# Will this change to a Trainium2 kernel pass its check?

The kernel runs 3 model parts in a row (gemma, jetmoe, whisper) on the 8 cores of one Trainium2 chip. It is written with Tile and Bass and kept as a source tree under src/, which a build step joins into one file. The check builds it, runs it in the instruction-level simulator with the race detector on, and compares the outputs with a reference. The source before the change passes.

## The change

~~~diff
--- a/src/common/ring.py
+++ b/src/common/ring.py
@@ -12,8 +12,8 @@
         self.n, self.pieces, self.slots = n, list(pieces), {}
         self.parts = [1] * len(self.pieces)
         self.used = {}
-    def feed(self, name, numbers, after=None, parts=1):
-        sync = self.nc.sync
+    def feed(self, name, numbers, after=None, parts=1, in_flight=None):
+        sync, issued = self.nc.sync, []
         with section(self.tc, name, after) as done:
             done(self.issued, 1, *(self.slots[slot] for slot in sorted({i % self.n for i in numbers})))
             sync.sem_inc(self.issued, 1)
@@ -24,12 +24,17 @@
                 dst, self.parts[i], width = self._place(i, shape), parts, shape[-1] // parts
                 for n in range(parts):
                     at = (slice(None),) * len(shape) + (ts(n, width),)
+                    if in_flight is not None and len(issued) >= in_flight:
+                        sync.wait_ge(*issued[-in_flight])
                     sync.dma_start(out=dst[at], in_=src[at]).then_inc(self.fed[i % self.n], 16)
+                    issued.append((self.fed[i % self.n], self._landed(i) - 16 * (parts - 1 - n)))
     def _place(self, i, shape):
         dst = self.slots[i % self.n][:, 0 : prod(shape)]
         return dst.rearrange("p (a d) -> p a d", a=shape[0]) if len(shape) == 2 else dst
     def wait(self, engine, i):
-        engine.wait_ge(self.fed[i % self.n], 16 * sum(self.parts[i % self.n : i + 1 : self.n]))
+        engine.wait_ge(self.fed[i % self.n], self._landed(i))
+    def _landed(self, i):
+        return 16 * sum(self.parts[i % self.n : i + 1 : self.n])
     def piece(self, i):
         self.used[i % self.n] = self.slots[i % self.n]
         return self.slots[i % self.n]
--- a/src/jetmoe/body.py
+++ b/src/jetmoe/body.py
@@ -23,7 +23,7 @@
 def preload(k, function):
     k.nc.scalar.preload_act_table(dict(silu=AF.Silu)[function])
 STAGES = dict(
-    preload=preload, resume=lambda k: k.resume(), squares=sum_squares, transpose=transpose_tile, gather=gather_tile, take=evacuate_tile, half=evacuate_half,
+    preload=preload, squares=sum_squares, transpose=transpose_tile, gather=gather_tile, take=evacuate_tile, half=evacuate_half,
     norms=norm_scales, prepare_scales=slot_scales_prepare, gathered=evacuate_gathered,
     products=shared_products, activate=shared_activate, turn=shared_turn, load_slots=load_slots_in_use,
 )
@@ -32,7 +32,7 @@
         "squares:0 transpose:0 gather:0 take:0",
         "transpose:1 gather:1 half:1:0:act half:1:1:dve squares:1 preload:silu",
         "products:0",
-        """norms:0:2 products:1 activate:0 activate:1 resume squares:2 transpose:2 gather:2 take:2 norms:2:3 turn:0
+        """norms:0:2 products:1 activate:0 activate:1 squares:2 transpose:2 gather:2 take:2 norms:2:3 turn:0
         products:2 activate:2 turn:1""",
     )
     play(k, order[step], STAGES)
--- a/src/jetmoe/layer.py
+++ b/src/jetmoe/layer.py
@@ -12,7 +12,6 @@
         super().__init__(program, "jetmoe", out, REGIONS, BANKS)
         self.x, self.x_rows, self.x_own = None, x_rows, None
         self.ws = {}
-        self.resume = None
         self.beside = []
         self.p = Pipeline(self)
         self.ring = Ring(program, RING, weight_pieces(self.ins))
--- a/src/schedule.py
+++ b/src/schedule.py
@@ -66,9 +66,6 @@
             run(routing, 1)
     return between
 def beside_output(gemma, moe, routing):
-    def resume():
-        feed(moe, (9, 11, 12), after=gemma.ex_out.release(gemma.rows_out[NT - 1]))
-    moe.resume = resume
     def between(t):
         if t == 0:
             load_shared(moe, 0)
@@ -81,7 +78,7 @@
         elif t == NT - 1:
             gemma.free("hid")
             gemma.own_tile()
-            feed(moe, (3,), after=gemma.ex_out.release(gemma.parts[1]), parts=BESIDE)
+            feed(moe, (3, 9, 11, 12), after=gemma.ex_out.release(gemma.parts[1]), parts=BESIDE, in_flight=3)
             moe.x = gemma.next
             moe.x_own = gemma.own
             moe.input_tiles()
~~~

## Review

The change drops resume, moves pieces 9, 11 and 12 into the feed of piece 3 and adds waits between parts of one feed. Which files and lines of src/ name feed, Ring and the fed semaphores?

~~~text
$ grep -rnE 'feed\(|Ring\(|\.fed|\.issued|resume|ring\.|BESIDE|RING\b' src
src/jetmoe/body.py:26:    preload=preload, resume=lambda k: k.resume(), squares=sum_squares, transpose=transpose_tile, gather=gather_tile, take=evacuate_tile, half=evacuate_half,
src/jetmoe/body.py:35:        """norms:0:2 products:1 activate:0 activate:1 resume squares:2 transpose:2 gather:2 take:2 norms:2:3 turn:0
src/jetmoe/body.py:69:        done(p.tile3, 4, *used, k.hid, *k.bank, *k.ring.read())
src/jetmoe/body.py:81:        done(p.summed, TB, k.hid, *summing, *k.ring.read())
src/jetmoe/body.py:83:    last = [n for n in range(first, end) if not k.ring.has_later(2 * N_PIECES + n)]
src/jetmoe/body.py:85:        done(p.spent, count + 1, k.ring.slots[(2 * N_PIECES + n) % k.ring.n])
src/jetmoe/body.py:103:        k.nc.gpsimd.wait_ge(k.ring.freed, SEND_BEHIND)
src/jetmoe/body.py:154:    k.free(*(f"slot{i}" for i in range(k.ring.n)))
src/jetmoe/config.py:22:RING = 14
src/jetmoe/layer.py:6:    AHEAD, BATCHES, CAP, D, DSL, FSJ, FSL, HIDDEN, IN_SBUF, LAST, ND, NF, N_GROUPS, OWN, PIECE, RING, T, TB, TURNS, batch_width,
src/jetmoe/layer.py:15:        self.resume = None
src/jetmoe/layer.py:18:        self.ring = Ring(program, RING, weight_pieces(self.ins))
src/jetmoe/layer.py:22:        self.ring.slots |= {i: self.tile(f"slot{i}", f"ring{i}", [P, PIECE]) for i in numbers}
src/schedule.py:18:BESIDE = 8
src/schedule.py:30:        feed(moe, range(4, 9))
src/schedule.py:41:        feed(moe, (10,), [10, *range(moe.ring.n, len(moe.ring.pieces))])
src/schedule.py:55:def feed(moe, slots, pieces=None, **how):
src/schedule.py:57:    moe.ring.feed(f"ring{slots[0]}", pieces or slots, **how)
src/schedule.py:63:            feed(moe, (0,))
src/schedule.py:69:    def resume():
src/schedule.py:70:        feed(moe, (9, 11, 12), after=gemma.ex_out.release(gemma.rows_out[NT - 1]))
src/schedule.py:71:    moe.resume = resume
src/schedule.py:75:            feed(moe, (1, 2))
src/schedule.py:79:            feed(moe, (13,), parts=BESIDE)
src/schedule.py:84:            feed(moe, (3,), after=gemma.ex_out.release(gemma.parts[1]), parts=BESIDE)
src/common/ring.py:11:        self.fed, self.freed, self.issued = sems.ring("fed", n), sems.get("freed"), sems.get("issued")
src/common/ring.py:15:    def feed(self, name, numbers, after=None, parts=1):
src/common/ring.py:18:            done(self.issued, 1, *(self.slots[slot] for slot in sorted({i % self.n for i in numbers})))
src/common/ring.py:19:            sync.sem_inc(self.issued, 1)
src/common/ring.py:27:                    sync.dma_start(out=dst[at], in_=src[at]).then_inc(self.fed[i % self.n], 16)
src/common/ring.py:32:        engine.wait_ge(self.fed[i % self.n], 16 * sum(self.parts[i % self.n : i + 1 : self.n]))
src/common/ring.py:64:        self.left = [prod(ring.pieces[first + n].shape) // block for n in range(pieces)]
src/common/ring.py:68:            self.ring.wait(self.engine, self.first + self.waited)
src/common/ring.py:70:        return self.ring.piece(self.first + n)
src/common/ring.py:74:            sems = [*sems, self.ring.freed]
src/common/ring.py:75:            if self.spent is not None and not self.ring.has_later(self.first + n):
src/common/exchange.py:4:RING = 40
src/common/exchange.py:7:    n = sends + lanes if program.exchanges else RING
src/common/exchange.py:8:    assert sends + lanes <= RING
~~~

The grep listed every feed: slots 4 to 8, 10, 0, 1 and 2, 13, then 3, and the late 9, 11, 12, all in src/schedule.py, with Ring in src/common/ring.py. How does Ring choose slots, parts and thresholds?

~~~text
$ cat -n src/common/ring.py | sed -n '1,80p'
1	from math import prod
2	from typing import NamedTuple
3	from src.common.hw import ts
4	from src.common.sync import section
5	class Piece(NamedTuple):
6	    src: object
7	    shape: tuple
8	class Ring:
9	    def __init__(self, program, n, pieces):
10	        self.tc, self.nc, sems = program.tc, program.nc, program.sems
11	        self.fed, self.freed, self.issued = sems.ring("fed", n), sems.get("freed"), sems.get("issued")
12	        self.n, self.pieces, self.slots = n, list(pieces), {}
13	        self.parts = [1] * len(self.pieces)
14	        self.used = {}
15	    def feed(self, name, numbers, after=None, parts=1):
16	        sync = self.nc.sync
17	        with section(self.tc, name, after) as done:
18	            done(self.issued, 1, *(self.slots[slot] for slot in sorted({i % self.n for i in numbers})))
19	            sync.sem_inc(self.issued, 1)
20	            for i in numbers:
21	                if i >= self.n:
22	                    sync.wait_ge(self.freed, i - self.n + 1)
23	                src, shape = self.pieces[i]
24	                dst, self.parts[i], width = self._place(i, shape), parts, shape[-1] // parts
25	                for n in range(parts):
26	                    at = (slice(None),) * len(shape) + (ts(n, width),)
27	                    sync.dma_start(out=dst[at], in_=src[at]).then_inc(self.fed[i % self.n], 16)
28	    def _place(self, i, shape):
29	        dst = self.slots[i % self.n][:, 0 : prod(shape)]
30	        return dst.rearrange("p (a d) -> p a d", a=shape[0]) if len(shape) == 2 else dst
31	    def wait(self, engine, i):
32	        engine.wait_ge(self.fed[i % self.n], 16 * sum(self.parts[i % self.n : i + 1 : self.n]))
33	    def piece(self, i):
34	        self.used[i % self.n] = self.slots[i % self.n]
35	        return self.slots[i % self.n]
36	    def read(self):
37	        used, self.used = list(self.used.values()), {}
38	        return used
39	    def has_later(self, i):
40	        return i + self.n < len(self.pieces)
41	    def last_pieces(self):
42	        return [i for i in range(len(self.pieces)) if not self.has_later(i)]
43	class Sums:
44	    def __init__(self, banks, spans, width, stride):
45	        self.banks, self.spans, self.width, self.stride = banks, spans, width, stride
46	    def find(self, n):
47	        return next((b, n - first) for b, (first, count) in enumerate(self.spans) if first <= n < first + count)
48	    def opens(self, n):
49	        return self.find(n)[1] == 0
50	    def completes(self, n):
51	        b, place = self.find(n)
52	        return place == self.spans[b][1] - 1
53	    def __getitem__(self, n):
54	        b, place = self.find(n)
55	        return self.banks[b][:, place * self.stride : place * self.stride + self.width]
56	    def all_of(self, b):
57	        columns = self.banks[b][:, 0 : self.spans[b][1] * self.stride]
58	        return columns.rearrange("p (a s) -> p a s", s=self.stride)[:, :, 0 : self.width]
59	def spans(count, per_bank):
60	    return [(first, min(per_bank, count - first)) for first in range(0, count, per_bank)]
61	class Reader:
62	    def __init__(self, ring, engine, signal, first, pieces, block, spent=None):
63	        self.ring, self.engine, self.signal, self.first, self.spent = ring, engine, signal, first, spent
64	        self.left = [prod(ring.pieces[first + n].shape) // block for n in range(pieces)]
65	        self.waited = 0
66	    def piece(self, n):
67	        while self.waited <= n:
68	            self.ring.wait(self.engine, self.first + self.waited)
69	            self.waited += 1
70	        return self.ring.piece(self.first + n)
71	    def took(self, n, instruction, *sems):
72	        self.left[n] -= 1
73	        if self.left[n] == 0:
74	            sems = [*sems, self.ring.freed]
75	            if self.spent is not None and not self.ring.has_later(self.first + n):
76	                sems.append(self.spent)
77	        self.signal(instruction, *sems)
~~~

Ring.feed puts every part's DMA on the sync engine with 16 increments on fed[i % n], and the new partial threshold can lie below the total of a piece; resume fed 9, 11 and 12 only after rows_out[NT - 1]. Hazards: slots 9, 11, 12 over live gemma memory; a partial count that another part reaches; the sync engine blocking; a changed parts total. What follows in between(t), and which frees precede the feed?

~~~text
$ cat -n src/schedule.py | sed -n '68,110p'
68	def beside_output(gemma, moe, routing):
69	    def resume():
70	        feed(moe, (9, 11, 12), after=gemma.ex_out.release(gemma.rows_out[NT - 1]))
71	    moe.resume = resume
72	    def between(t):
73	        if t == 0:
74	            load_shared(moe, 0)
75	            feed(moe, (1, 2))
76	            run(routing, 1)
77	        elif t == 1:
78	            gemma.free("got0")
79	            feed(moe, (13,), parts=BESIDE)
80	            run(routing)
81	        elif t == NT - 1:
82	            gemma.free("hid")
83	            gemma.own_tile()
84	            feed(moe, (3,), after=gemma.ex_out.release(gemma.parts[1]), parts=BESIDE)
85	            moe.x = gemma.next
86	            moe.x_own = gemma.own
87	            moe.input_tiles()
88	            gemma.spare = spare_columns(moe)
89	        elif t == NT + 1:
90	            gemma.free("got1", "got2", "got3", "parts")
91	            jetmoe_body.connect_hidden(moe)
92	        if t >= NT - 1:
93	            jetmoe_body.early_tiles(moe, t - NT + 1)
94	    return between
~~~

The lines showed hid freed before the feed of piece 3 at t equal to NT - 1, while got1, got2, got3 and parts are freed later at NT + 1. In which file are the ring regions of slots 3, 9, 11 and 12 defined?

~~~text
$ grep -rnE 'ring\{|ring[0-9]+|REGIONS|"hid"|"got|rows_out|"parts"|"late"|"rows"|"moe_slots"' src
src/jetmoe/body.py:95:    with section(k.tc, "rows") as done:
src/jetmoe/layer.py:9:from src.jetmoe.plan import BANKS, REGIONS
src/jetmoe/layer.py:12:        super().__init__(program, "jetmoe", out, REGIONS, BANKS)
src/jetmoe/layer.py:22:        self.ring.slots |= {i: self.tile(f"slot{i}", f"ring{i}", [P, PIECE]) for i in numbers}
src/jetmoe/layer.py:57:        self.hid = self.tile("hid", "hid", [P, NF, CAP])
src/jetmoe/layer.py:70:        super().__init__(k.sems, *names, **dict.fromkeys(("full", "cut", "turned", "rows"), N_GROUPS))
src/jetmoe/overflow.py:52:        wd=tile("wd", [P, NF, CHUNK]), sg=tile("sg", [P, P], F32), rows=tile("rows", [P, CHUNK], F32), gates=tile("gates", [P, E]),
src/jetmoe/overflow.py:90:    k.nc.vector.tensor_scalar(s["rows"], ps, s["weight"], None, ALU.mult)
src/jetmoe/overflow.py:91:    k.nc.sync.dma_start(out=out, in_=s["rows"])
src/jetmoe/plan.py:3:REGIONS = dict(
src/whisper/layer.py:5:from src.whisper.plan import BANKS, REGIONS
src/whisper/layer.py:8:        super().__init__(program, "whisper", out, REGIONS, BANKS)
src/whisper/mlp.py:23:    k.hid = tile("tokens", "hid", [P, NM, T])
src/whisper/plan.py:2:REGIONS = dict(
src/schedule.py:36:        gemma.free("late", "rows", "sums", "pair", "x1_own", "next")
src/schedule.py:57:    moe.ring.feed(f"ring{slots[0]}", pieces or slots, **how)
src/schedule.py:70:        feed(moe, (9, 11, 12), after=gemma.ex_out.release(gemma.rows_out[NT - 1]))
src/schedule.py:78:            gemma.free("got0")
src/schedule.py:82:            gemma.free("hid")
src/schedule.py:90:            gemma.free("got1", "got2", "got3", "parts")
src/gemma/down.py:14:    k.g_m2 = one_plus(k, "late", "g_m2", k.g_m2_raw[:], [P, COLS])
src/gemma/down.py:38:        out=k.rows_out[t][:], in0=k.y2[:], in1=k.y2[:], scale=1.0 / D, scalar=0.0, op0=ALU.mult, op1=ALU.add,
src/gemma/down.py:50:    scaled_sum(nc, k.rows_out[t][:], k.y2[:], r[:, 5:6], k.x1_own[:, t, :])
src/gemma/down.py:51:    hand_over_blocks(k.ex_out, k.next[t][:], k.rows_out[t][:])
src/gemma/down.py:52:    k.stream.store((k.own_rows[ts(t, P), :], k.rows_out[t][:]))
src/gemma/layer.py:5:from src.gemma.plan import BANKS, REGIONS
src/gemma/layer.py:8:        super().__init__(program, "gemma", out, REGIONS, BANKS)
src/gemma/layer.py:25:        self.g_m2_raw = tile("rows", "g_m2_raw", [P, COLS])
src/gemma/layer.py:64:        self.junk = tile("late", "junk", [P, COLS])
src/gemma/layer.py:70:        self.row, self.rows = tile("mid", "row", [P, P], F32), tile("mid", "rows", [P, P], F32)
src/gemma/layer.py:73:        self.r = [tile("late", f"r{t}", [P, 9], F32) for t in range(NT)]
src/gemma/layer.py:74:        self.x1 = tile("late", "x1", [P, NT, COLS])
src/gemma/layer.py:85:        regions = [["hid"] * NG] * (NT - 1) + [["hid_last", "hid_last", "hid_end"]]
src/gemma/layer.py:91:        self.got = [tile(f"got{t}", f"got{t}", [P, N_CORES, COLS]) for t in range(NT)]
src/gemma/layer.py:92:        self.parts = [tile("parts", f"part{h}", [P, D // 2]) for h in range(2)]
src/gemma/layer.py:95:        self.rows_out = [tile("rows", f"row_out{t}", [P, COLS]) for t in range(NT)]
src/gemma/layer.py:96:        token = tile("rows", "token", [P, OWN], F32)
src/gemma/layer.py:100:        self.same = tile("rows", "same", [P, N_CORES, OWN], F32)
src/gemma/plan.py:2:REGIONS = dict(
src/gemma/plan.py:23:    **{f"got{t}": area("F G", at, 4608) for t, at in enumerate((18432, 9216, 4608, 0))},
~~~

Regions come from src/jetmoe/plan.py, src/gemma/plan.py and src/whisper/plan.py; rows_out lies in rows, freed at line 36 of src/schedule.py. At which offsets does src/jetmoe/plan.py place slots 3, 9, 11 and 12?

~~~text
$ cat -n src/jetmoe/plan.py | sed -n '1,70p'
1	from src.common.arena import SLOT, area
2	from src.common.hw import ACT, DVE
3	REGIONS = dict(
4	    gates=area("A", 4416, 160),
5	    small=area("H1", 0, 2 * SLOT),
6	    ws=area("D2", SLOT, 5632),
7	    ws_first=area("H2", 18688, 5632),
8	    hT=area("D0 D1", 20992, 5376),
9	    last=area("C", 2 * SLOT, 1088),
10	    more=area("C", 17536, 448),
11	    xT=area("D0 D1", 26368, 8192),
12	    hsT=area("F", 13824, 4608),
13	    hsT_last=area("D0 D1", 34560, 1536),
14	    s_send=area("D2", 2 * SLOT, 2048),
15	    hs_all=area("F", 0, 11264),
16	    next=area("F", 11264, 2560),
17	    s_recv=area("H2", 0, 4096),
18	    y_recv=area("A B", 0, 5120),
19	    y_recv_last=area("A B", 5120, 3072),
20	    near=area("E", 0, 8704),
21	    own=area("H2", 19520, 2560),
22	    own_last=area("H2", 22720, 1536),
23	    sg=area("H2", 4736, 14784),
24	    hid=area("D0 D1", 26368, 7392),
25	    yw=area("D2", SLOT, SLOT),
26	    y_send=area("D0 D1", 20992, 5120),
27	    y_send_last=area("F G", 24576, 3072),
28	    slot0=area("H1", 2 * SLOT, SLOT),
29	    slot1=area("C", 0, SLOT),
30	    slot2=area("C", SLOT, SLOT),
31	    slot3=area("D0", 0, SLOT),
32	    slot4=area("D3", 0, SLOT),
33	    slot5=area("D3", SLOT, SLOT),
34	    slot6=area("H0", 0, SLOT),
35	    slot7=area("H0", SLOT, SLOT),
36	    slot8=area("H0", 2 * SLOT, SLOT),
37	    slot9=area("D2", 0, SLOT),
38	    slot10=area("D2", SLOT, SLOT),
39	    slot11=area("E", 0, SLOT),
40	    slot12=area("D0", SLOT, SLOT),
41	    slot13=area("G", 0, SLOT),
42	    dense=area("C"),
43	)
44	BANKS = dict(route=6, weigh=7)
45	DOWN_BANKS = ((0, 3), (3, 3), (6, 2), (8, 2), (10, 3), (13, 3))
46	CUT_BANKS = ({DVE: 0, ACT: 1}, {DVE: 2, ACT: 3}, {DVE: 4}, {ACT: 5})
47	TURN_BANKS = ((6, 7), (0, 1), (2, 3), (4, 5))
48	SUM_BANKS = ({DVE: 2, ACT: 3}, {DVE: 6, ACT: 7}, {ACT: 0}, {ACT: 1})
49	LAST_BANKS = (4, 5)
50	LATE_BANKS = (0, 1)
51	LATE, KEPT = ("own", "small", "y_recv_last", "y_send_last"), ("near", "next", "own_last")
~~~

The regions of the first model lie in src/gemma/plan.py, where got0 to got3 were printed as areas in F G. At which offsets lie its regions, above all rows, late, parts, hid, hid_last, hid_end and next?

~~~text
$ cat -n src/gemma/plan.py | sed -n '1,60p'
1	from src.common.arena import SLOT, area
2	REGIONS = dict(
3	    late=area("A", 0, 4416),
4	    rows=area("B"),
5	    mid=area("C"),
6	    x=area("D0"),
7	    xT=area("D1"),
8	    w_in=area("D2"),
9	    mix=area("D3"),
10	    wo=area("E"),
11	    h2=area("F"),
12	    wr=area("G"),
13	    w0=area("H0"),
14	    w1=area("H1"),
15	    w2=area("H2"),
16	    **{f"w_down{q}": area("D0 D1 D2", 10368 * q, 10368) for q in range(4)},
17	    x1_own=area("D2", 13824, 2304),
18	    hid=area("E", 0, 6912),
19	    hid_last=area("D3", 16384, 1536),
20	    hid_end=area("E", SLOT, 768),
21	    sums=area("C", 2 * SLOT, 1152),
22	    pair=area("H2", 0, 2304),
23	    **{f"got{t}": area("F G", at, 4608) for t, at in enumerate((18432, 9216, 4608, 0))},
24	    parts=area("F G", 13824, 4608),
25	    own=area("D0 D1", 16384, 4608),
26	    next=area("H2", 2304, 16384),
27	)
28	BANKS = dict(
29	    xT=(0, 1, 6), rot=7, k=2, v=3, q=(4, 5), scores=6, pT=1, mix=7,
30	    gain_a=3, row=(5, 1, 1, 1), y=(2, 3), sum_y=0, x1T=0, r2=6,
31	    gate=(4, 2), up=(5, 3),
32	    gate_pipe=(0, 2, 4), up_pipe=(1, 3, 5),
33	    y2=(0, 1, 2, 3, 4, 5), sum_y2=7,
34	)
~~~

Slot 3 is D0 from 0, slot 12 D0 from SLOT, slot 9 D2 from 0, slot 11 E from 0; gemma's w_down0 to w_down3 span D0 D1 D2 and its hid lies in E, own in D0 D1, x1_own in D2. Who frees w_down in src/gemma/layer.py?

~~~text
$ cat -n src/gemma/layer.py | sed -n '60,125p'
60	            }
61	            for i in range(2)
62	        ]
63	        self.yg = [tile("w2", f"yg{t}", [P, COLS], F32) for t in range(NT)]
64	        self.junk = tile("late", "junk", [P, COLS])
65	        self.junk_x = tile("w2", "junk_x", [P, D])
66	        for name in ("sx", "sx_eps", "ra"):
67	            setattr(self, name, tile("mid", name, [P, NT], F32))
68	    def mlp_tiles(self):
69	        tile = self.tile
70	        self.row, self.rows = tile("mid", "row", [P, P], F32), tile("mid", "rows", [P, P], F32)
71	        self.shares = [tile("mid", f"shares{t}", [P, N_CORES, 1], F32) for t in range(NT)]
72	        self.added = [tile("mid", f"added{t}", [P, N_CORES + 1], F32) for t in range(NT)]
73	        self.r = [tile("late", f"r{t}", [P, 9], F32) for t in range(NT)]
74	        self.x1 = tile("late", "x1", [P, NT, COLS])
75	        self.x1T = [(tile("mid", f"x1T{t}", [P, 2, P]), tile("mid", f"x1r{t}", [16, 2, P])) for t in range(NT)]
76	        self.r2 = tile("mid", "r2", [P, NT, P], F32)
77	        self.diag = tile("mid", "diag", [P, 2, P])
78	        gate = tile("mid", "gate", [P, 3, P], F32)
79	        self.gu = [
80	            {"gate": gate, "gelu": tile("mid", f"gelu{i}", [P, 3, P]), "up": tile("mid", f"up{i}", [P, 3, P])}
81	            for i in range(2)
82	        ]
83	    def hidden_tiles(self):
84	        self.free("wo")
85	        regions = [["hid"] * NG] * (NT - 1) + [["hid_last", "hid_last", "hid_end"]]
86	        self.hid = {(t, g): self.tile(regions[t][g], f"hid{t}{g}", [P, 3, P]) for t in range(NT) for g in range(NG)}
87	    def output_tiles(self):
88	        self.free("h2", "w2", "wr", "mid")
89	        tile = self.tile
90	        self.x1_own = tile("x1_own", "x1_own", [P, NT, COLS])
91	        self.got = [tile(f"got{t}", f"got{t}", [P, N_CORES, COLS]) for t in range(NT)]
92	        self.parts = [tile("parts", f"part{h}", [P, D // 2]) for h in range(2)]
93	        self.y2, self.pair = tile("sums", "y2", [P, COLS], F32), tile("pair", "pair", [P, 2, COLS], F32)
94	        self.next = [tile("next", f"next{t}", [P, NEXT]) for t in range(NT)]
95	        self.rows_out = [tile("rows", f"row_out{t}", [P, COLS]) for t in range(NT)]
96	        token = tile("rows", "token", [P, OWN], F32)
97	        self.nc.vector.tensor_reduce(
98	            out=token[:], in_=self.c.ident32[:].rearrange("p (c i) -> p i c", i=OWN), axis=AX, op=ALU.add
99	        )
100	        self.same = tile("rows", "same", [P, N_CORES, OWN], F32)
101	        every = token[:].rearrange("p (c i) -> p c i", c=1).to_broadcast([P, N_CORES, OWN])
102	        take(self.nc, DVE, self.same[:], every)
103	    def own_tile(self):
104	        self.free(*(f"w_down{q}" for q in range(4)), "hid_last", "hid_end")
105	        self.own = self.tile("own", "own", [P, D])
106	        self.nc.gpsimd.memset(self.own[:], 0.0)
~~~

Line 104 of src/gemma/layer.py, in own_tile, frees w_down0 to w_down3, hid_last and hid_end. The sizes stay unknown, and both plans import area and SLOT from src/common/arena. What are SLOT, the parts A to H and the offset rules there?

~~~text
$ cat -n src/common/arena.py | sed -n '1,80p'
1	from math import prod
2	from src.common.hw import BANK, BF16, BYTES, F32
3	SBUF_BYTES = 212832
4	GRAIN = 32
5	SLOT = 8192
6	AREAS = dict(
7	    constants=2080,
8	    A=4576,
9	    B=3840,
10	    C=17984,
11	    D0=18432,
12	    D1=18432,
13	    D2=18432,
14	    D3=18432,
15	    E=9216,
16	    F=18432,
17	    G=9216,
18	    H0=24576,
19	    H1=24576,
20	    H2=24576,
21	)
22	def area(names, at=0, size=None):
23	    order, names = list(AREAS), names.split()
24	    first = order.index(names[0])
25	    assert order[first : first + len(names)] == names, names
26	    whole = sum(AREAS[name] for name in names)
27	    size = whole - at if size is None else size
28	    assert at + size <= whole, (names, at, size)
29	    return sum(AREAS[name] for name in order[:first]) + at, size
30	assert sum(AREAS.values()) <= SBUF_BYTES
31	class Arena:
32	    def __init__(self, sbuf, psum):
33	        self.sbuf, self.psum = sbuf, psum
34	        self.live = []
35	        self.held = {}
36	        self.banks = 0
37	    def place(self, owner, lo, hi, name, shape, dtype):
38	        for a, b, other, tile in self.live:
39	            assert hi <= a or b <= lo, f"{owner} {name} [{lo}, {hi}) would land on {other} {tile} [{a}, {b})"
40	        self.live.append((lo, hi, owner, name))
41	        return self.sbuf.tile(list(shape), dtype, name=f"{owner[0]}_{name}", offset=lo)
42	    def release(self, owner):
43	        self.live = [one for one in self.live if one[2] != owner]
44	    def bank(self, bank, shape, dtype, name):
45	        n = -(-prod(shape[1:]) * BYTES[dtype] // BANK)
46	        taken = self.held.keys() & set(range(bank, bank + n))
47	        assert not taken, f"{name} on banks {taken}, which {self.held} hold"
48	        self.banks += 1
49	        return self.psum.tile(list(shape), dtype, name=f"{name}_{self.banks}", offset=bank * BANK)
50	class Map:
51	    def __init__(self, arena, layer, regions, banks=()):
52	        self.arena, self.layer, self.regions, self.banks = arena, layer, regions, dict(banks)
53	        self.used = dict.fromkeys(regions, 0)
54	    def tile(self, region, name, shape, dtype=BF16):
55	        (base, size), at = self.regions[region], self.used[region]
56	        n = (prod(shape[1:]) * BYTES[dtype] + GRAIN - 1) // GRAIN * GRAIN
57	        assert at + n <= size, f"{self.layer} {region} is full at {name}: {at} + {n} > {size}"
58	        self.used[region] = at + n
59	        return self.arena.place((self.layer, region), base + at, base + at + n, name, shape, dtype)
60	    def free(self, *regions):
61	        for region in regions:
62	            self.used[region] = 0
63	            self.arena.release((self.layer, region))
64	    def close(self):
65	        self.free(*self.regions)
66	        self.let_go()
67	    def hold(self, banks, shape, dtype=F32):
68	        tiles = [self.arena.bank(bank, shape, dtype, f"{self.layer}_held") for bank in banks]
69	        self.arena.held |= dict.fromkeys(banks, self.layer)
70	        return tiles
71	    def let_go(self, *banks):
72	        for bank in banks or [bank for bank, layer in self.arena.held.items() if layer == self.layer]:
73	            del self.arena.held[bank]
74	    def bank(self, use, shape, dtype=F32, turn=0):
75	        banks = self.banks[use] if isinstance(use, str) else use
76	        bank = banks if isinstance(banks, int) else banks[turn % len(banks)]
77	        return self.arena.bank(bank, shape, dtype, f"{self.layer}_{use if isinstance(use, str) else 'bank'}")
~~~

Offsets with SLOT 8192 give slot 12 D0 8192 to 16384, below own at 16384, slot 9 D2 0 to 8192, below x1_own at 13824, and slot 11 E 0 to 8192, where hid is freed at line 82 of src/schedule.py; own_tile frees w_down, which spans D0 D1 D2. So that placement appears free. The lines leave open whether partial counts of one semaphore are admissible. Where do the docs speak of semaphore races and of DMA completion order?

~~~text
$ grep -rnE 'semaphore race|[Ss]emaphore.*(order|race|ambig)|(complete|land|finish).*out of order|DMA.*(order|in flight)' docs
(library or docs, not printed)
~~~

The grep pointed to docs/trainium-docs/engines/05-dma-engines.md, lines 131, 147 and 152, which speak of queue order and of two transfers in flight on one semaphore. What do these lines say a wait for 16 means when later transfers on the same semaphore are in flight?

~~~text
$ cat -n docs/trainium-docs/engines/05-dma-engines.md | sed -n '129,160p'
(library or docs, not printed)
~~~

Line 152 of the DMA page says that, with two transfers in flight on one semaphore, a wait for the earlier one's count can pass before its data has fully landed, because early engine completions of the later one fill the count. Lines 147 to 150 say that a transfer runs on up to sixteen engines and that each engine it uses posts its own increment. Which waits over src/ already throttle the transfers in flight?

~~~text
$ grep -rnE 'wait_ge|then_inc\(' src
src/jetmoe/dispatch.py:47:    accumulate(k.nc, out, pairs, start=False, skip_group_check=True).then_inc(p.scales, 1)
src/jetmoe/dispatch.py:48:    k.nc.vector.wait_ge(p.scales, 1)
src/jetmoe/dispatch.py:49:    take(k.nc, DVE, k.slot_rstd[:], out).then_inc(p.scales, 1)
src/jetmoe/down.py:25:                k.nc.tensor.wait_ge(p.upped, need)
src/jetmoe/down.py:38:    engine(k.nc, which).wait_ge(p.full[g], 1)
src/jetmoe/down.py:42:    last.then_inc(p.cut[g], 1)
src/jetmoe/down.py:46:    nc.tensor.wait_ge(p.cut[g], len(CUT_BANKS[g]))
src/jetmoe/down.py:48:        nc.tensor.wait_ge(p.rows[g - 1], 2)
src/jetmoe/down.py:57:    engine(k.nc, which).wait_ge(p.turned[g], u + 1)
src/jetmoe/down.py:60:    take(k.nc, which, dst, src).then_inc(p.rows[g], 1)
src/jetmoe/body.py:75:        k.nc.tensor.wait_ge(p.upped, N_BANKS)
src/jetmoe/body.py:103:        k.nc.gpsimd.wait_ge(k.ring.freed, SEND_BEHIND)
src/jetmoe/shared.py:19:        act.then_inc(p.tile3, 1)
src/jetmoe/shared.py:20:        nc.vector.wait_ge(p.tile3, 1)
src/jetmoe/shared.py:25:        mult.then_inc(p.tile3, 1)
src/jetmoe/shared.py:31:        nc.tensor.wait_ge(p.tile3, 2)
src/jetmoe/shared.py:36:        turn.then_inc(p.tile3, 1)
src/jetmoe/shared.py:37:        nc.scalar.wait_ge(p.tile3, 3)
src/jetmoe/shared.py:43:        copy.then_inc(p.tile3, 1)
src/jetmoe/shared.py:59:        k.nc.tensor.wait_ge(p.sent, b - 1)
src/jetmoe/shared.py:68:        k.nc.scalar.wait_ge(p.summed, b + 1)
src/jetmoe/shared.py:69:        take(k.nc, ACT, k.s_send[:, b, :], shared_down_place(k, b)).then_inc(p.sent, 1)
src/jetmoe/routed.py:31:    last, wait = NF - 1, k.nc.tensor.wait_ge
src/jetmoe/routed.py:45:    wait = k.nc.tensor.wait_ge
src/jetmoe/routed.py:62:    k.nc.vector.wait_ge(p.scaled, N_BANKS)
src/whisper/mlp.py:91:            last.then_inc(summed, 1)
src/gemma/mlp.py:43:            last.then_inc(pe, 1)
src/gemma/mlp.py:47:        nc.vector.wait_ge(act, 1)
src/common/sync.py:34:        on.wait_ge(completed, first + n + 1)
src/common/sync.py:35:        issue().then_inc(sem, 1)
src/common/sync.py:46:            instruction.then_inc(queue[0], 1)
src/common/stream.py:29:                        sync.wait_ge(*pieces[i - in_flight(i)])
src/common/stream.py:30:                    sync.dma_start(out=dst, in_=src).then_inc(at[0], 16)
src/common/ring.py:22:                    sync.wait_ge(self.freed, i - self.n + 1)
src/common/ring.py:27:                    sync.dma_start(out=dst[at], in_=src[at]).then_inc(self.fed[i % self.n], 16)
src/common/ring.py:32:        engine.wait_ge(self.fed[i % self.n], 16 * sum(self.parts[i % self.n : i + 1 : self.n]))
~~~

Lines 29 and 30 of src/common/stream.py already throttle the sync engine with an in_flight count, beside ring.py. How many semaphores does that stream rotate over, and can two of its transfers in flight share one?

~~~text
$ cat -n src/common/stream.py | sed -n '1,60p'
1	from typing import NamedTuple
2	from src.common.hw import SP, engine
3	from src.common.sync import section, start_after
4	SLOTS = 24
5	class Load(NamedTuple):
6	    tiles: list
7	    pieces: list
8	def load(tile, src, dst=None):
9	    return Load([tile], [(tile[:] if dst is None else dst, src)])
10	def load_in_steps(tile, src, step):
11	    cuts = [slice(i, i + step) for i in range(0, src.shape[1], step)]
12	    return Load([tile], [(tile[:, cut], src[:, cut]) for cut in cuts])
13	class Stream:
14	    def __init__(self, tc, sems):
15	        self.tc, self.nc, self.sems = tc, tc.nc, sems
16	        self.slots = sems.ring("load", SLOTS)
17	        self.turn = 0
18	    def section(self, name, loads, after=None, in_flight=lambda i: SLOTS):
19	        sync, pieces, count = self.nc.sync, [], [0] * SLOTS
20	        with section(self.tc, name, after) as done:
21	            for tiles, parts in loads:
22	                for dst, src in parts:
23	                    slot, self.turn = self.turn, (self.turn + 1) % SLOTS
24	                    count[slot] += 16
25	                    i, at = len(pieces), (self.slots[slot], count[slot])
26	                    done(*at, *tiles)
27	                    pieces.append(at)
28	                    if i >= in_flight(i):
29	                        sync.wait_ge(*pieces[i - in_flight(i)])
30	                    sync.dma_start(out=dst, in_=src).then_inc(at[0], 16)
31	    def behind(self, loads, after):
32	        for n, (dst, src) in enumerate(piece for _, pieces in loads for piece in pieces):
33	            start = self.nc.sync.dma_start(out=dst, in_=src)
34	            if n == 0:
35	                start_after(self.tc, start.ins, after, "keep bulk loads out of the exchange's way")
36	    def aside(self, *pieces):
37	        for dst, src in pieces:
38	            self.nc.scalar.dma_start(out=dst, in_=src)
39	    def store(self, *pieces, which=SP):
40	        for dst, src in pieces:
41	            engine(self.nc, which).dma_start(out=dst, in_=src)
~~~

The stream turns over SLOTS equal to 24 semaphores with 24 in flight by default, so within a section a reused one is waited for first; ring.py now puts eight parts on one fed semaphore with three in flight. Open point: the detector's exact rule for shared waits was not printed. What does the check report for the changed kernel, above all for the first added wait on fed[3]?

## Verdict

1. The change feeds pieces 3, 9, 11 and 12 in one section at NT - 1, each in eight parts, and makes the sync engine wait before a new part for the part three back.
2. Memory: slot 12 is D0 8192 to 16384, below own at 16384; slot 9 is D2 0 to 8192, below x1_own at 13824; slot 11 is E 0 to 8192. hid and w_down are freed at schedule.py 82 and layer.py 104, before the feed. An overlap is unlikely.
3. Counts: readers compute their total from parts, 16 * 8 for these pieces.
4. Before, ring.py waited on fed for whole pieces alone. stream.py throttles too, but over 24 semaphores with 24 in flight by default, so a reused semaphore is waited for first.
5. Now the fourth part of piece 3 waits for fed[3] >= 16 while parts one, two and three, 16 each on that same semaphore, are in flight. The DMA page says that up to sixteen engines post single increments independently, so later parts can fill that count.
6. This weighs most. The detector's rule was not read, so it stays open, but a SemaphoreRace there is likely. The added waits look only for DMAs issued earlier, so a deadlock is unlikely.

Forecast: semaphore race.

## The check

~~~text
tile_stack_gemma_jetmoe_whisper_b.py: 50 modules, 3254 lines
E   concourse.bass_interp.WorkerRaceCondition: Worker process crashed during simulation: 1 (exit code 1), 2 (exit code 1), 3 (exit code 1), 4 (exit code 1), 5 (exit code 1), 6 (exit code 1), 7 (exit code 1), 8 (exit code 1)
E   Worker 1 raised bass_rust.SemaphoreRace: SP (I-4446) waits for semaphore $194 fed3 >= 16, which can be met by SP (I-4442) (incremented it to 16) and also by SP (I-4444) (incremented it to 48): on hardware the wait may pass after either.
E   (The other workers' errors are in this exception's `raised`, and on stderr.)
1 failed
~~~

## Finding the cause

The check reported a SemaphoreRace: SP waits for fed3 >= 16, which I-4442, incrementing to 16, and I-4444, incrementing to 48, can both meet. How do the lines of Ring.feed now order pieces and parts, and which piece and part does each throttle wait name?

~~~text
$ cat -n src/common/ring.py | sed -n '13,42p'
13	        self.parts = [1] * len(self.pieces)
14	        self.used = {}
15	    def feed(self, name, numbers, after=None, parts=1, in_flight=None):
16	        sync, issued = self.nc.sync, []
17	        with section(self.tc, name, after) as done:
18	            done(self.issued, 1, *(self.slots[slot] for slot in sorted({i % self.n for i in numbers})))
19	            sync.sem_inc(self.issued, 1)
20	            for i in numbers:
21	                if i >= self.n:
22	                    sync.wait_ge(self.freed, i - self.n + 1)
23	                src, shape = self.pieces[i]
24	                dst, self.parts[i], width = self._place(i, shape), parts, shape[-1] // parts
25	                for n in range(parts):
26	                    at = (slice(None),) * len(shape) + (ts(n, width),)
27	                    if in_flight is not None and len(issued) >= in_flight:
28	                        sync.wait_ge(*issued[-in_flight])
29	                    sync.dma_start(out=dst[at], in_=src[at]).then_inc(self.fed[i % self.n], 16)
30	                    issued.append((self.fed[i % self.n], self._landed(i) - 16 * (parts - 1 - n)))
31	    def _place(self, i, shape):
32	        dst = self.slots[i % self.n][:, 0 : prod(shape)]
33	        return dst.rearrange("p (a d) -> p a d", a=shape[0]) if len(shape) == 2 else dst
34	    def wait(self, engine, i):
35	        engine.wait_ge(self.fed[i % self.n], self._landed(i))
36	    def _landed(self, i):
37	        return 16 * sum(self.parts[i % self.n : i + 1 : self.n])
38	    def piece(self, i):
39	        self.used[i % self.n] = self.slots[i % self.n]
40	        return self.slots[i % self.n]
41	    def read(self):
42	        used, self.used = list(self.used.values()), {}
~~~

Lines 20 to 30 showed that all parts of a piece run back to back on one fed semaphore and that the wait at line 28 names the part three back. The cure under test takes the parts in the outer loop and the pieces in the inner one. Does the check pass once consecutive DMAs of this feed alternate between four semaphores?

The message names the SP wait for fed3 >= 16, which I-4442 (to 16) and I-4444 (to 48) can both meet. In src/common/ring.py the loop at line 25 issues all eight parts of piece 3 with then_inc on fed[3] at line 29, and in_flight=3 lets three of them run together. Before the fourth part, line 28 waits for issued[-3], which is fed3 at 16, while the first three parts can bring the count to 48. Each part is split over DMA engines that post their increments separately, so the count of 16 may be made up from later parts. Lines 27, 28 and 30, added by the change, together with in_flight=3 in src/schedule.py, set this off; without them fed[3] was waited for at its total alone.

~~~diff
--- a/src/common/ring.py
+++ b/src/common/ring.py
@@ -17,12 +17,12 @@
         with section(self.tc, name, after) as done:
             done(self.issued, 1, *(self.slots[slot] for slot in sorted({i % self.n for i in numbers})))
             sync.sem_inc(self.issued, 1)
-            for i in numbers:
-                if i >= self.n:
-                    sync.wait_ge(self.freed, i - self.n + 1)
-                src, shape = self.pieces[i]
-                dst, self.parts[i], width = self._place(i, shape), parts, shape[-1] // parts
-                for n in range(parts):
+            for n in range(parts):
+                for i in numbers:
+                    if i >= self.n:
+                        sync.wait_ge(self.freed, i - self.n + 1)
+                    src, shape = self.pieces[i]
+                    dst, self.parts[i], width = self._place(i, shape), parts, shape[-1] // parts
                     at = (slice(None),) * len(shape) + (ts(n, width),)
                     if in_flight is not None and len(issued) >= in_flight:
                         sync.wait_ge(*issued[-in_flight])
~~~

The check likely passes: the feed cycles over fed3, fed9, fed11 and fed12, and before a semaphore is used again the wait three DMAs back has already named its last part, so each holds one part in flight. Feeds with one part or one piece keep their order.

~~~text
tile_stack_gemma_jetmoe_whisper_b.py: 50 modules, 3254 lines
Relative error of output 0 in the simulator: 8.000e-03
Relative error of output 1 in the simulator: 9.048e-03
Relative error of output 2 in the simulator: 1.020e-02
1 passed
~~~

## Why

In the changed src/common/ring.py, feed put the eight parts of piece 3 one after another on fed3, 16 each, and with in_flight=3 SP waited for fed3 >= 16 before the fourth part, while the first three could bring fed3 to 48. The check named this wait in a SemaphoreRace: I-4442 (to 16) and I-4444 (to 48) could both meet it. With parts in the outer loop and pieces in the inner one, the feed cycled over fed3, fed9, fed11 and fed12, with in_flight=3 and the early feed of pieces 9, 11 and 12 kept, and the check passed. In these runs, a wait on a fed semaphore failed where its count lay below what the DMAs already issued on it could reach, and held where its count was their full sum.

Read before the verdict: src/common/ring.py:1-80, src/schedule.py:68-110, src/jetmoe/plan.py:1-70, src/gemma/plan.py:1-60, src/gemma/layer.py:60-125, src/common/arena.py:1-80, docs/trainium-docs/engines/05-dma-engines.md:129-160, src/common/stream.py:1-60.
